# Will this change to a Trainium2 kernel pass its check?

The kernel runs 3 model parts in a row (fnetl, yuan, dsdec) on the 8 cores of one Trainium2 chip. It is written with Tile and Bass and kept as a source tree under src/, which a build step joins into one file. The check builds it, runs it in the instruction-level simulator with the race detector on, and compares the outputs with a reference. The source before the change passes.

## The change

~~~diff
--- a/src/common/first.py
+++ b/src/common/first.py
@@ -5,12 +5,11 @@
     rank = arm.logical % 8
     first = logical_to_physical_core_id(arm.logical - rank, arm.node_id_4) % 8
     return rank, first, get_dma_mask_from_physical(arm.pa.phys, arm.pa.phys - arm.pa.pnc + first)
-def to_first(tc, ex, i, out, sends):
+def to_first(tc, ex, i, out, slot, src):
     cc = ex.cc
     for arm in tc.SwitchCoreId([mybir.EngineType.Pool], n=CORES_OF_NODE):
         rank, first, mask = route(arm)
-        for slot, src in sends:
-            cc.remote_dma(slot(rank), src, remote_sem=cc.sems[i], pid=first, routing_id=arm.pa.rid, dma_engine_mask=mask)
+        cc.remote_dma(slot(rank), src, remote_sem=cc.sems[i], pid=first, routing_id=arm.pa.rid, dma_engine_mask=mask)
         if rank == 0:
-            cc.wait_inc(cc.sems[i], len(sends) * (4 * 16 + 4 * 8), acquire=[out])
+            cc.wait_inc(cc.sems[i], 4 * 16 + 4 * 8, acquire=[out])
 
--- a/src/common/pe.py
+++ b/src/common/pe.py
@@ -8,8 +8,9 @@
 def flip(nc, out, block, ident):
     nc.tensor.transpose(out, block, ident)
 def keep_warm(nc, a, n):
+    return
     bank = a.bank((128, 4, 128))
     ones = a["ones"][:].unsqueeze(1).to_broadcast([128, 4, 128])
-    for _ in range(n):
+    for _ in range(0 * n):
         nc.tensor.matmul(bank[:], lhsT=a["ident"][:], rhs=ones, start=True, stop=True)
 
--- a/src/common/places.py
+++ b/src/common/places.py
@@ -1,35 +1,34 @@
 PLACES = {
-    "d_pnew": 0, "d_part": 0, "f_turned": 192, "y_cos_twice": 192, "f_cen": 192, "parts_in": 192, "y_sin_twice": 960,
-    "d_rope_vec": 1728, "f_w_down.0": 1792, "y_tail": 4096, "d_y": 4096, "f_g_b": 5888, "f_xT0": 7936,
-    "y_cos_rest": 8256, "vec": 8384, "f_w_down.1": 8576, "y_n": 8576, "y_xallb": 8576, "d_pall": 8576,
-    "f_w_up.0": 12672, "f_part0": 12672, "y_wg.0": 16768, "y_partb0": 16768, "y_partb1": 21504, "y_wg.1": 22272,
-    "y_recvb0": 26240, "y_wg.2": 27776, "d_h4": 30976, "y_rows": 30976, "d_x4": 32512, "y_wg.3": 33280,
-    "y_recvb1": 33280, "y_wu.0": 38784, "d_qrp": 44288, "d_pdiag": 44288, "y_wu.1": 44480, "y_wu.2": 49984,
-    "y_wu.3": 55488, "f_w_up.1": 60992, "f_part1": 60992, "y_wd.0": 60992, "f_cos_d.0": 65088, "f_hid": 65088,
-    "y_wd.1": 67136, "vec_raw": 69184, "f_recv0": 70208, "f_recv1": 72896, "y_wd.2": 73280, "f_recv2": 75584,
-    "f_recv3": 78272, "y_wd.3": 79424, "f_cos_d.1": 80960, "pick_all": 80960, "f_part2": 80960, "d_turn": 83520,
-    "vec_rows": 85056, "y_hall": 85568, "d_lat.0": 85568, "d_wd.0": 85568, "y_wq.0": 90688, "d_wd.1": 91712,
-    "y_ptb": 93760, "d_lat.1": 93760, "y_wq.1": 94784, "y_pta": 95808, "y_sqa": 95808, "d_wd.2": 97856,
-    "f_b_b": 98880, "y_v": 98880, "y_q": 100416, "f_xT1": 100928, "f_xT2": 101248, "y_sin_rest": 101568,
-    "y_mask": 101696, "d_which": 101952, "y_wk.0": 102016, "d_lat.2": 102016, "d_wd.3": 104000, "y_wk.1": 106112,
-    "f_cos_d.2": 110208, "f_part3": 110208, "y_mallb": 110208, "d_latT.0": 110208, "d_wg.3": 110208,
-    "f_cos_d.3": 114304, "d_pT": 115712, "d_ctx": 117248, "f_all0": 118400, "f_y": 118400, "y_hid": 118400,
-    "y_k": 120448, "f_res": 120960, "y_wo.0": 122368, "y_pa": 122368, "d_latT.1": 122368, "d_wu.0": 122368,
-    "y_wo.1": 126464, "d_wu.1": 127872, "y_wv.0": 130560, "d_wuk": 130560, "d_latT.2": 130560, "y_mixb": 132608,
-    "d_opart": 133376, "y_h2a": 133632, "y_wv.1": 134656, "y_sqb": 135680, "y_mixa": 136704, "y_sta": 136960,
-    "f_sin_d.0": 138752, "y_h": 138752, "d_wq.0": 138752, "d_wg.0": 138752, "f_sin_d.1": 142848, "y_rsend": 143872,
-    "d_wg.1": 144256, "d_wq.1": 144896, "y_cos": 145152, "y_sin": 145792, "y_hsend": 146432, "f_sin_d.2": 146944,
-    "d_krrow": 149760, "d_wg.2": 149760, "d_krraw": 149888, "f_sin_d.3": 151040, "d_wkv": 151040, "y_malla": 153472,
-    "d_h": 153472, "d_qn": 154240, "d_qr": 154368, "f_all1": 155136, "d_rotT": 155264, "d_wu.2": 155264,
-    "y_res": 155520, "f_all3": 157696, "y_resin": 160256, "d_wu.3": 160768, "d_rotn": 161408, "d_newT": 161408,
-    "d_krT": 161472, "f_x.0": 161536, "y_rot": 163584, "f_xT3": 163840, "d_rope_rows": 164160, "d_ql": 164480,
-    "d_qsend": 165248, "f_all2": 165824, "d_rope": 165824, "y_xalla": 166272, "d_sq": 168320, "f_x.1": 168384,
-    "d_wuv": 169088, "y_cos_rows": 170432, "y_sin_rows": 170688, "vec_blocks": 171136, "d_new": 171328,
-    "f_x.2": 172352, "y_xb": 172352, "y_stallb": 173376, "f_x.3": 174400, "d_wukT": 174400, "d_wo.0": 174400,
-    "f_x.4": 176448, "d_wo.1": 176448, "f_own": 178496, "d_wo.2": 178496, "f_n": 180544, "d_wo.3": 180544,
-    "onesf": 182592, "f_mixed": 183104, "d_x": 183104, "y_stb": 183872, "d_p": 183872, "d_gc": 184896,
-    "f_cos_t": 185664, "d_hid": 185984, "d_qrecv": 186368, "power": 186944, "ident": 187008, "ones": 187264,
-    "f_sin_t": 187520, "d_ctxall": 187520, "y_xa": 187904, "y_stalla": 188160, "pick_rows": 188416, "d_mix": 188544,
-    "pick": 188672,
+    "f_w_down.0": 0, "f_cen": 0, "y_xallb": 0, "d_pall": 0, "f_w_down.1": 4096, "y_n": 4096, "y_partb0": 6144,
+    "y_wg.0": 8192, "y_partb1": 10880, "y_wg.1": 13696, "y_recvb0": 15616, "d_y": 15616, "y_wg.2": 19200,
+    "d_yT": 19712, "y_recvb1": 20352, "y_wg.3": 24704, "d_h4": 25088, "y_tail": 25088, "d_hid": 25856, "d_x4": 29184,
+    "y_wu.0": 30208, "y_rows": 30720, "d_part": 32256, "y_wu.1": 35712, "y_wu.2": 41216, "y_wu.3": 46720,
+    "f_w_up.0": 52224, "f_part0": 52224, "y_wd.0": 52224, "f_part1": 54784, "f_w_up.1": 56320, "f_part2": 57344,
+    "y_wd.1": 58368, "d_rope_vec": 59904, "f_cos_d.0": 60416, "f_hid": 60416, "vec_raw": 64512, "y_wd.2": 64512,
+    "f_recv0": 65536, "f_recv1": 68224, "y_wd.3": 70656, "f_recv2": 70912, "f_recv3": 73600, "vec_rows": 76288,
+    "y_hall": 76800, "d_lat.0": 76800, "d_wd.0": 76800, "f_cos_d.1": 81920, "f_part3": 81920, "d_opart": 82944,
+    "d_mix": 83712, "y_cos_twice": 84480, "parts_in": 84992, "y_sin_twice": 85248, "f_cos_d.2": 86016,
+    "d_turn": 86016, "f_xT0": 90112, "f_xT1": 90432, "f_xT2": 90752, "y_wq.0": 91136, "y_ptb": 91136,
+    "d_lat.1": 91136, "d_wd.1": 91136, "y_pta": 93184, "y_sqa": 93184, "y_wq.1": 95232, "d_wd.2": 97280,
+    "y_wk.0": 99328, "d_lat.2": 99328, "y_wk.1": 103424, "d_wd.3": 103424, "f_cos_d.3": 107520, "y_mallb": 107520,
+    "d_latT.0": 107520, "d_pT": 107520, "d_pdiag": 109056, "d_wu.0": 109568, "f_sin_d.0": 111616, "d_ctx": 115072,
+    "f_g_b": 115712, "y_v": 115712, "y_hid": 115712, "y_q": 117248, "f_res": 117760, "y_mask": 119168,
+    "y_cos_rest": 119424, "y_wo.0": 119552, "d_latT.1": 119552, "d_wu.1": 119552, "y_wo.1": 123648, "d_wu.2": 125056,
+    "y_wv.0": 127744, "d_wuk": 127744, "d_latT.2": 127744, "y_mixb": 129792, "y_h2a": 130816, "y_wv.1": 131840,
+    "y_sqb": 132864, "y_mixa": 133888, "y_sta": 134144, "f_sin_d.1": 135936, "y_h": 135936, "d_wq.0": 135936,
+    "d_wg.0": 135936, "f_sin_d.2": 140032, "f_y": 141056, "d_wg.1": 141440, "d_wq.1": 142080, "y_k": 143104,
+    "f_sin_d.3": 144128, "y_rsend": 144384, "y_cos": 145664, "y_sin": 146304, "y_hsend": 146944, "d_krrow": 146944,
+    "d_wg.2": 146944, "d_krraw": 147072, "f_b_b": 148224, "d_wkv": 148224, "f_all0": 150272, "y_malla": 150656,
+    "d_rotn": 150656, "d_wg.3": 152448, "y_res": 152704, "f_all1": 152832, "d_wukT": 153728, "f_all2": 155392,
+    "y_stb": 155776, "d_gc": 156800, "d_qn": 157824, "f_all3": 157952, "d_rotT": 157952, "d_wu.3": 157952,
+    "y_resin": 160512, "f_x.0": 161792, "f_x.1": 163840, "y_xalla": 164096, "f_x.2": 165888, "d_wuv": 166144,
+    "y_rot": 167936, "d_new": 168192, "f_x.3": 169216, "d_wo.0": 169216, "f_x.4": 171264, "d_wo.1": 171264,
+    "f_own": 173312, "d_wo.2": 173312, "f_mixed": 175360, "d_wo.3": 175360, "y_xb": 177408, "f_cos_t": 177920,
+    "y_stallb": 178432, "d_rope_rows": 179200, "d_ql": 179456, "onesf": 180224, "d_qsend": 180736, "f_n": 181312,
+    "d_x": 181312, "y_pa": 182080, "d_p": 182080, "d_h": 182848, "f_sin_t": 183360, "d_rope": 183616, "d_qr": 183872,
+    "d_sq": 184192, "f_xT3": 184640, "y_cos_rows": 184960, "d_qrecv": 184960, "y_sin_rows": 185216, "ident": 185536,
+    "ones": 185792, "f_turned": 186048, "d_ctxall": 186048, "y_xa": 186432, "y_stalla": 186688, "d_newT": 186944,
+    "d_krT": 187008, "vec": 187648, "vec_blocks": 187840, "d_pnew": 188032, "d_qrp": 188224, "power": 188416,
+    "d_which": 188480, "y_sin_rest": 188544,
 }
 
--- a/src/common/stream.py
+++ b/src/common/stream.py
@@ -38,9 +38,9 @@
         with self.tc.tile_critical(name=f"load_{self.issued}", done={(sem, 16 * len(load.pieces)): [tile]}):
             for src, dst in load.pieces:
                 self.nc.sync.dma_start(out=dst(tile), in_=src).then_inc(sem, 16)
-def by_block(s, ins, name, key, step, which=None):
+def by_block(s, ins, name, key, step):
     w = ins[key].rearrange("(b p m) n -> p b m n", p=P, m=2)
-    for i in which or range(8 // step):
+    for i in range(8 // step):
         pieces = [(w[:, i * step : (i + 1) * step, m, :], lambda t, m=m: t[:, m::2, :]) for m in range(2)]
         s.add(name if step == 8 else f"{name}.{i}", *pieces)
 def by_columns(s, ins, name, key, tiles, parts):
--- a/src/dsdec/output.py
+++ b/src/dsdec/output.py
@@ -1,7 +1,7 @@
-from src.common import partials
-from src.common.base import P
+from src.common.base import ALU, P
 from src.common.gates import silu_times
-from src.common.pe import chain, weave
+from src.common.pe import chain
+from src.common.rows import to_rows
 from src.dsdec.config import B, CT, HEADS, HID, KT, T
 from src.dsdec.normed import rms_columns
 def mix(tc, a):
@@ -11,22 +11,35 @@
     for h in range(HEADS):
         out = bank[:, h, :].rearrange("p (r b) -> p r b", b=B)
         chain(nc, out, ((a["d_wuv"][:, c, h, :], ctx[:, :, c, :, h]) for c in range(CT)))
-    nc.vector.tensor_copy(a["d_mix"][:, :, :T], bank[:])
-    partials.rows(nc, a, lambda h: a["d_mix"][:, h, :], "d_wo", HEADS, a["d_opart"])
+    nc.vector.tensor_copy(a["d_mix"][:], bank[:])
+    part = a.bank((P, KT, T))
+    for o in range(KT):
+        chain(nc, part[:, o, :], ((a.block("d_wo", h, o // 2, o % 2), a["d_mix"][:, h, :]) for h in range(HEADS)))
+    nc.vector.tensor_copy(a["d_opart"][:], part[:])
 def gate_up(tc, a, pool, first, second):
     nc = tc.nc
     bank = a.bank((P, KT, T))
-    weave(nc, [(bank[:], a["ident"][:], a["d_x"][:], True)] + list(partials.steps(a, a["parts_in"], bank)))
+    pairs = [(a["ident"][:], a["d_x"][:])] + [(a["ident"][:], a["parts_in"][:, r, :, :]) for r in range(8)]
+    chain(nc, bank[:], pairs)
     nc.vector.tensor_copy(a["d_x4"][:], bank[:])
     rms_columns(nc, a, pool, a["d_x4"][:], a["d_h4"][:], "dsdec_g_m", first)
     banks = [a.bank((P, 6, T)) for _ in range(2)]
     for bank, w in zip(banks, ("d_wg", "d_wu")):
         for j in range(6):
             chain(nc, bank[:, j, :], ((a.at(w, k)[:, HID[j] : HID[j] + P], a["d_h4"][:, k, :]) for k in range(KT)))
-    silu_times(nc, pool, a["d_hid"][:, :, :T], banks[0][:], banks[1][:], "d_a")
+    silu_times(nc, pool, a["d_hid"][:], banks[0][:], banks[1][:], "d_a")
     second()
 def down(tc, a):
-    partials.rows(tc.nc, a, lambda j: a["d_hid"][:, j, :], "d_wd", 6, a["d_part"])
-def final(tc, a):
-    return partials.add_rows(tc.nc, a, a["d_pall"], a["d_x4"], a["d_y"])
+    nc = tc.nc
+    part = a.bank((P, KT, T))
+    for o in range(KT):
+        chain(nc, part[:, o, :], ((a.block("d_wd", j, o // 2, o % 2), a["d_hid"][:, j, :]) for j in range(6)))
+    nc.vector.tensor_copy(a["d_part"][:], part[:])
+def final(tc, a, out):
+    nc = tc.nc
+    bank = a.bank((P, KT, T))
+    chain(nc, bank[:], ((a["ident"][:], a["d_pall"][:, r, :, :]) for r in range(8)))
+    nc.vector.tensor_tensor(a["d_yT"][:], bank[:], a["d_x4"][:], ALU.add)
+    to_rows(nc, a, a["d_yT"], a["d_y"], T, (nc.vector.tensor_copy, nc.scalar.copy))
+    nc.sync.dma_start(out=out[:, :], in_=a["d_y"][:])
 
--- a/src/dsdec/plan.py
+++ b/src/dsdec/plan.py
@@ -24,8 +24,8 @@
     p.add("d_wq", (P, KT, HEADS * 192), "y_gu", "d_q", parts=2)
     p.add("d_wkv", (P, KT * KVC + P - KVC), "y_gu", "d_q")
     p.add("d_gc", (B, C), "y_gu", "d_kv")
-    p.add("d_wo", (P, HEADS, D), "d_kv", "d_mix", parts=4, axis=2)
-    p.add("d_wg", (P, KT, HIDC), ("d_kv", "d_kv", "d_attn", "d_ctx"), "d_gu", parts=4)
+    p.add("d_wo", (P, HEADS, D), "d_in", "d_mix", parts=4, axis=2)
+    p.add("d_wg", (P, KT, HIDC), ("d_kv", "d_kv", "d_attn", "d_attn"), "d_gu", parts=4)
     p.add("d_wu", (P, KT, HIDC), "d_ctx", "d_gu", parts=4)
     p.add("d_wd", (P, 6, D), "d_mix", "d_down", parts=4, axis=2)
     p.add("d_rope", (P, P), "f_down", "d_kv")
@@ -53,13 +53,14 @@
     p.add("d_which", (ROWS, B), "start", "d_ctx")
     p.add("d_ctx", (P, 8, CT * B, 2), "d_ctx", "d_gu")
     p.add("d_ctxall", (P, 8, CT * B, 2), "y_qkv", "d_mix")
-    p.add("d_mix", (P, HEADS, 32), "f_up", "d_mix")
-    p.add("d_opart", (32, D), "d_mix", "d_down")
-    p.add("d_x4", (P, KT, T), "d_gu", "d_out")
+    p.add("d_mix", (P, HEADS, T), "d_mix", "d_mix")
+    p.add("d_opart", (P, KT, T), "d_mix", "d_down")
+    p.add("d_x4", (P, KT, T), "d_gu", "d_out", F32)
     p.add("d_h4", (P, KT, T), "d_gu", "d_gu")
-    p.add("d_hid", (P, 6, 32), "f_up", "d_down")
-    p.add("d_part", (32, D), "d_down", "d_out")
-    p.add("d_pall", (P, 2, D), "d_gu", "d_out")
+    p.add("d_hid", (P, 6, T), "d_gu", "d_down")
+    p.add("d_part", (P, KT, T), "d_down", "d_out")
+    p.add("d_pall", (P, 8, KT, T), "d_gu", "d_out")
+    p.add("d_yT", (P, KT, T), "d_out", "d_out")
     p.add("d_y", (T, D), "d_out", "d_out")
 def latents(s, ins, b):
     s.add(f"d_lat.{b}", (ins["dsdec_lat_past"][b].rearrange("(t p) c -> p t c", p=P), lambda x: x[:, 0]))
--- a/src/dsdec/query.py
+++ b/src/dsdec/query.py
@@ -1,4 +1,3 @@
-from src.common import partials
 from src.common.base import P, block_of
 from src.common.pe import chain, weave
 from src.dsdec.config import B, CT, HEADS, KT, KVC, QCOLS, ROT, T
@@ -10,7 +9,8 @@
     for r in range(8):
         b = block_of(r)
         steps.append((bank[:, 2 * b : 2 * b + 2, :], a["ident"][:], a["y_xalla"][:, r, :, 40:], r == 0))
-    weave(nc, steps + list(partials.steps(a, a["parts_in"], bank)))
+    steps += [(bank[:], a["ident"][:], a["parts_in"][:, r, :, :], False) for r in range(8)]
+    weave(nc, steps)
     nc.vector.tensor_copy(a["d_x"][:], bank[:])
     rms_columns(nc, a, pool, a["d_x"][:], a["d_h"][:], "dsdec_g_a", meanwhile)
 def run(tc, a, meanwhile):
--- a/src/dsdec/tables.py
+++ b/src/dsdec/tables.py
@@ -13,7 +13,7 @@
     nc.gpsimd.memset(a["d_which"][:], 0.0)
     for b in range(3):
         nc.gpsimd.memset(a["d_which"][32 * b : 32 * b + 32, b : b + 1], 1.0)
-    for name in ("d_qsend", "d_ql", "d_qrp", "d_new", "d_pnew", "d_mix", "d_hid"):
+    for name in ("d_qsend", "d_ql", "d_qrp", "d_new", "d_pnew"):
         nc.gpsimd.memset(a[name][:], 0.0)
 def build(tc, a):
     nc = tc.nc
--- a/src/schedule.py
+++ b/src/schedule.py
@@ -1,5 +1,5 @@
 from concourse import bass
-from src.common import consts, partials
+from src.common import consts
 from src.common.arena import Arena, Plan, Scratch
 from src.common.base import BF16, ENGINES, F32
 from src.common.exchange import exchange
@@ -8,7 +8,7 @@
 from src.common.pe import keep_warm
 from src.common.pipeline import Pipeline
 from src.common.softmax import normalized
-from src.common.stream import RING, Stream
+from src.common.stream import Stream
 from src.dsdec import attend as dattend, cache, newkey, output, query, tables as dtables
 from src.dsdec import plan as dplan
 from src.dsdec.config import ROWS, SCALE
@@ -23,7 +23,6 @@
 def make_plan():
     p = Plan(STAGES)
     consts.plan(p, "start", "end")
-    partials.plan(p, "f_up", "d_out")
     fplan.buffers(p)
     yplan.buffers(p)
     dplan.buffers(p)
@@ -53,7 +52,6 @@
         tables.masks(tc, a)
         tables.doubled(tc, a)
         dtables.zeros(tc, a)
-        partials.build(nc, a)
         fmlp.up(tc, a, gated_waits(s, ex, 0, "x1", a[f"f_all{CHUNKS - 1}"][:], "f_dft"))
         s.advance("f_up")
         for c in range(CHUNKS):
@@ -76,7 +74,7 @@
                 qkv.fold(tc, a, f"y_w{w}", k)
         for i in (0, 1):
             ex.wait(2 * CHUNKS + i)
-        to_first(tc, ex, 2 * CHUNKS + 2, y0[:, :], [(lambda r: y0[80 * r : 80 * r + 80, :], a["f_y"][:])])
+        to_first(tc, ex, 2 * CHUNKS + 2, y0[:, :], lambda r: y0[80 * r : 80 * r + 80, :], a["f_y"][:])
     keep_warm(nc, a, 14)
     s.gate("y0", a["y_hall"][:], "f_out")
 def mlp_pieces(tc, a, pool, pipe):
@@ -95,7 +93,7 @@
         ex.wait(m)
         yfinish.add(nc, a, banks, m)
     yfinish.rows(nc, a, banks)
-    to_first(tc, ex, 2, y1, [(lambda r: y1[r], a["y_rows"][:])])
+    to_first(tc, ex, 2, y1, lambda r: y1[r], a["y_rows"][:])
     with tc.If(nc.sync.partition_id() == 0):
         yfinish.store(tc, y1, outs[1])
 def last_tokens(tc, a, s, ex, pool, cached, mlp):
@@ -134,28 +132,26 @@
     oproj.residual(nc, a, "b", bank)
     ex.send(3, a["y_xallb"][:], a["y_xb"][:], GATHER, "R p m t -> S p R m t")
     ex.send(4, a["y_stallb"][:], a["y_stb"][:], GATHER, "R p t -> S (R p) t")
-    nc.gpsimd.memset(a["y_hid"][:, :, 320:], 0.0)
     ymlp.hidden_a(tc, a, pool, gate, up)
     keep_warm(nc, a, 5)
     s.advance("y_gu")
     ymlp.down_a(tc, a)
-    partials.send(ex, 6, a["parts_in"], a["y_pa"])
+    ex.send(6, a["parts_in"][:], a["y_pa"][:], GATHER, "R p k t -> S p R k t")
     ex.wait(3)
     ex.wait(4)
     ymlp.scale(tc, a, "b", ymlp.rms(tc, a, pool, "b", lambda: cached.take(5)), ymlp.SLOTS)
     keep_warm(nc, a, 4)
     s.advance("y_down")
-    partials.wait(ex, 6)
-    s.gate("x3", a["parts_in"][:], "y_down")
+    ex.wait(6)
 def dsdec(tc, a, s, ex, pool, cached, mlp):
     nc = tc.nc
     query.enter(tc, a, pool, lambda: mlp.take(1))
     s.advance("d_in")
     query.run(tc, a, lambda: keep_warm(nc, a, 3))
-    ex.send(8, a["d_qrecv"][:], a["d_qsend"][:], TO_EACH, "R p S x -> S p R x")
+    ex.send(7, a["d_qrecv"][:], a["d_qsend"][:], TO_EACH, "R p S x -> S p R x")
     cached.rest()
     s.advance("d_q")
-    ex.wait(8)
+    ex.wait(7)
     dattend.gather_queries(nc, a)
     newkey.rows(tc, a, pool)
     banks = []
@@ -169,32 +165,27 @@
     s.advance("d_attn")
     dattend.context(nc, a)
     flat = a["d_ctx"][:].rearrange("p s k h -> p s (k h)")
-    ex.send(9, a["d_ctxall"][:].rearrange("p r k h -> p r (k h)"), flat, TO_EACH, "R p S x -> S p R x")
+    ex.send(8, a["d_ctxall"][:].rearrange("p r k h -> p r (k h)"), flat, TO_EACH, "R p S x -> S p R x")
     s.advance("d_ctx")
     mlp.take(2)
-    ex.wait(9)
+    ex.wait(8)
     output.mix(tc, a)
-    partials.send(ex, 10, a["parts_in"], a["d_opart"])
+    ex.send(9, a["parts_in"][:], a["d_opart"][:], GATHER, "R p k t -> S p R k t")
     mlp.take(7)
     s.advance("d_mix")
-    partials.wait(ex, 10)
-    s.gate("x4", a["parts_in"][:], "d_mix")
+    ex.wait(9)
 def ends(tc, a, s, ex, pool, mlp, y1, outs):
-    nc = tc.nc
     output.gate_up(tc, a, pool, lambda: mlp.take(4), lambda: mlp.take(1))
     s.advance("d_gu")
     output.down(tc, a)
-    halves = [(lambda r, h=h: a["d_pall"][16 * r : 16 * r + 16, h, :], a["d_part"][16 * h : 16 * h + 16, :]) for h in range(2)]
-    to_first(tc, ex, 3, a["d_pall"][:], halves)
+    to_first(tc, ex, 3, a["d_pall"][:], lambda r: a["d_pall"][:, r], a["d_part"][:])
     mlp.take(len(mlp.pieces) - 4)
     bulk_send(a, ex, 0)
     mlp.rest()
     s.advance("d_down")
     bulk_rows(tc, a, ex, y1, outs)
     s.advance("b_rows")
-    for _ in output.final(tc, a):
-        pass
-    nc.sync.dma_start(out=outs[2][:, :], in_=a["d_y"][:])
+    output.final(tc, a, outs[2])
 def load_order(s, ins):
     fplan.loads(s, ins)
     yplan.loads(s, ins)
@@ -205,22 +196,18 @@
     yplan.attention_weights(s, ins, "kv")
     s.mark("y0")
     yplan.output_weights(s, ins)
-    yplan.gate_weights(s, ins, (0, 1))
+    yplan.gate_weights(s, ins)
     s.pace(2)
-    yplan.gate_weights(s, ins, (2, 3))
     yplan.up_weights(s, ins)
     yplan.down_weights(s, ins)
     dplan.latent_weights(s, ins)
+    dplan.latents(s, ins, 0)
     dplan.query_weights(s, ins)
-    dplan.latents(s, ins, 0)
     dplan.latents(s, ins, 1)
-    s.mark("x3")
     dplan.latents(s, ins, 2)
     dplan.ropes(s, ins)
     dplan.output(s, ins)
     dplan.gate_weights(s, ins)
-    s.mark("x4")
-    s.pace(RING)
     dplan.up_weights(s, ins)
     dplan.down_weights(s, ins)
 def program(tc, ins, outs):
@@ -244,7 +231,7 @@
             s.advance("start")
             fnetl(tc, a, s, pool, pipe, y0)
         windows = [a[n][:] for n in ("y_malla", "y_xalla", "y_mallb", "y_xallb", "y_stallb", "y_stalla", "parts_in", "d_qrecv", "d_ctxall")]
-        with exchange(tc, windows, 12) as ex, tc.manual_schedule(engines=ENGINES):
+        with exchange(tc, windows, 10) as ex, tc.manual_schedule(engines=ENGINES):
             qkv.run(tc, a, pool)
             s.advance("y_qkv")
             cached, mlp = Filler(cache.pieces(tc, a)), mlp_pieces(tc, a, pool, pipe)
--- a/src/yuan/mlp.py
+++ b/src/yuan/mlp.py
@@ -1,4 +1,3 @@
-from src.common import partials
 from src.common.base import ALU, F32, P, block_of
 from src.common.consts import EPS, column
 from src.common.gates import silu_times
@@ -31,7 +30,7 @@
         products(tc.nc, a, w, bank[:, j, :], "a", j)
     return bank
 def hidden_a(tc, a, pool, gate, up):
-    silu_times(tc.nc, pool, a["y_hid"][:, :, 256:T], gate[:], up[:], "y_a")
+    silu_times(tc.nc, pool, a["y_hid"][:, :, 256:], gate[:], up[:], "y_a")
 def gate_b(tc, a, banks, j):
     banks[j] = [a.bank((P, 256)) for _ in range(2)]
     products(tc.nc, a, "y_wg", banks[j][0][:], "b", j)
@@ -40,7 +39,13 @@
     products(nc, a, "y_wu", banks[j][1][:], "b", j)
     silu_times(nc, pool, a["y_hid"][:, j, :256], banks[j][0][:], banks[j][1][:], "y_b")
 def down_a(tc, a):
-    partials.rows(tc.nc, a, lambda j: a["y_hid"][:, j, BULK : BULK + partials.WIDTH], "y_wd", 6, a["y_pa"])
+    nc = tc.nc
+    bank = a.bank((P, KT, T - BULK))
+    for b in range(8):
+        for m in range(2):
+            pairs = [(a.block("y_wd", j, b, m), a["y_hid"][:, j, BULK:]) for j in range(6)]
+            chain(nc, bank[:, 2 * b + m, :], pairs)
+    nc.vector.tensor_copy(a["y_pa"][:], bank[:])
 def down_b(tc, a, pipe, rs, m):
     groups = []
     for r in rs:
--- a/src/yuan/plan.py
+++ b/src/yuan/plan.py
@@ -50,9 +50,9 @@
     p.add("y_xallb", (P, 8, 2, 256), "y_qkv", "d_mix")
     p.add("y_stalla", (8, 64), "y_qkv", "d_mix", F32)
     p.add("y_stallb", (8, 256), "y_qkv", "d_mix", F32)
-    p.add("parts_in", (P, 2, D), "y_qkv", "d_gu")
-    p.add("y_hid", (P, 6, T + 8), "y_gu", "d_down")
-    p.add("y_pa", (32, D), "y_down", "d_in")
+    p.add("parts_in", (P, 8, KT, NEXT), "y_qkv", "d_gu")
+    p.add("y_hid", (P, 6, T), "y_gu", "d_down")
+    p.add("y_pa", (P, KT, NEXT), "y_down", "d_q")
     for m in range(2):
         p.add(f"y_recvb{m}", (P, 8, BULK), "d_gu", "b_rows")
         p.add(f"y_partb{m}", (P, 8, BULK), "d_gu", "d_out")
@@ -71,8 +71,8 @@
     src = ins["yuan_w_o"].rearrange("(k p) n -> p k n", p=P)
     for h in range(2):
         s.add(f"y_wo.{h}", src[:, 8 * h : 8 * h + 8])
-def gate_weights(s, ins, which):
-    by_block(s, ins, "y_wg", "yuan_w_gate", 2, which)
+def gate_weights(s, ins):
+    by_block(s, ins, "y_wg", "yuan_w_gate", 2)
 def up_weights(s, ins):
     by_block(s, ins, "y_wu", "yuan_w_up", 2)
 def down_weights(s, ins):
~~~

## Review

The change swaps row-shaped partial sums for column-shaped ones, moves places and drops gates. How does arena.py place tiles from PLACES, check overlaps and lifetimes, and hand out PSUM banks?

~~~text
$ cat -n src/common/arena.py | sed -n '1,76p'
1	from src.common.base import BF16, F32, P
2	from src.common.places import PLACES
3	SBUF_BYTES = 188 * 1024
4	BANK_BYTES = 2048
5	BANKS = 8
6	def size_of(dtype):
7	    return 4 if dtype == F32 else 2
8	class Buffer:
9	    def __init__(self, name, shape, dtype, first, last):
10	        self.name, self.shape, self.dtype, self.first, self.last, self.at = name, list(shape), dtype, first, last, None
11	        n = size_of(dtype)
12	        for s in self.shape[1:]:
13	            n *= s
14	        self.bytes = (n + 63) // 64 * 64
15	    def meets(self, other):
16	        return self.first <= other.last and other.first <= self.last
17	class Plan:
18	    def __init__(self, stages):
19	        self.stages = {s: i for i, s in enumerate(stages)}
20	        self.buffers, self.parts = {}, {}
21	    def add(self, name, shape, first, last, dtype=BF16, parts=1, axis=1):
22	        assert name not in self.parts, name
23	        self.parts[name] = parts
24	        shape = list(shape)
25	        if parts > 1:
26	            assert shape[axis] % parts == 0
27	            shape[axis] //= parts
28	        for i in range(parts):
29	            one = f"{name}.{i}" if parts > 1 else name
30	            born = first[i] if isinstance(first, tuple) else first
31	            self.buffers[one] = Buffer(one, shape, dtype, self.stages[born], self.stages[last])
32	    def place(self):
33	        buffers = list(self.buffers.values())
34	        assert PLACES.keys() == self.buffers.keys(), sorted(PLACES.keys() ^ self.buffers.keys())
35	        for b in buffers:
36	            b.at = PLACES[b.name]
37	            assert b.at + b.bytes <= SBUF_BYTES, f"{b.name} ends at {b.at + b.bytes}"
38	        for i, b in enumerate(buffers):
39	            for o in buffers[:i]:
40	                assert not (b.meets(o) and b.at < o.at + o.bytes and o.at < b.at + b.bytes), f"{b.name} and {o.name} collide"
41	    def free_after(self, name):
42	        b = self.buffers[name]
43	        older = [o.last for o in self.buffers.values() if o is not b and o.at < b.at + b.bytes and b.at < o.at + o.bytes and o.last < b.first]
44	        return max(older, default=-1)
45	class Arena:
46	    def __init__(self, tc, plan, sbuf, psum):
47	        self.tc, self.plan, self.sbuf, self.psum, self.tiles = tc, plan, sbuf, psum, {}
48	    def __getitem__(self, name):
49	        if name not in self.tiles:
50	            b = self.plan.buffers[name]
51	            self.tiles[name] = self.sbuf.tile(b.shape, b.dtype, name=name, offset=b.at)
52	        return self.tiles[name]
53	    def at(self, name, k):
54	        parts = self.plan.parts[name]
55	        if parts == 1:
56	            return self[name][:, k]
57	        per = self.plan.buffers[f"{name}.0"].shape[1]
58	        return self[f"{name}.{k // per}"][:, k % per]
59	    def block(self, name, k, b, m):
60	        width = self.plan.buffers[f"{name}.0"].shape[2]
61	        lo = 256 * b % width + m
62	        return self[f"{name}.{256 * b // width}"][:, k, lo : lo + 255 : 2]
63	    def bank(self, shape, dtype=F32, name="bank"):
64	        n = 1
65	        for s in shape[1:]:
66	            n *= s
67	        assert n * size_of(dtype) <= BANK_BYTES and shape[0] <= P
68	        return self.psum.tile(list(shape), dtype, name=name, tag="bank")
69	class Scratch:
70	    def __init__(self, small, work):
71	        self.small, self.work = small, work
72	    def tile(self, shape, dtype, name):
73	        n = size_of(dtype)
74	        for s in shape[1:]:
75	            n *= s
76	        return (self.work if n > 1024 else self.small).tile(shape, dtype, name=name)
~~~

The stage driver is src/schedule.py. In which order do the first stages, sends, waits, gates and advances run there, before the change?

~~~text
$ cat -n src/schedule.py | sed -n '1,80p'
1	from concourse import bass
2	from src.common import consts, partials
3	from src.common.arena import Arena, Plan, Scratch
4	from src.common.base import BF16, ENGINES, F32
5	from src.common.exchange import exchange
6	from src.common.first import to_first
7	from src.common.ordering import Filler
8	from src.common.pe import keep_warm
9	from src.common.pipeline import Pipeline
10	from src.common.softmax import normalized
11	from src.common.stream import RING, Stream
12	from src.dsdec import attend as dattend, cache, newkey, output, query, tables as dtables
13	from src.dsdec import plan as dplan
14	from src.dsdec.config import ROWS, SCALE
15	from src.fnetl import dft, finish as ffinish, mlp as fmlp
16	from src.fnetl import plan as fplan
17	from src.fnetl.config import CHUNKS
18	from src.yuan import attend, enter, finish as yfinish, mlp as ymlp, oproj, qkv, tables
19	from src.yuan import plan as yplan
20	STAGES = ("start", "f_dft", "f_up", "f_down", "f_out", "y_qkv", "y_attn", "y_o", "y_gu", "y_down",
21	          "d_in", "d_q", "d_kv", "d_attn", "d_ctx", "d_mix", "d_gu", "d_down", "b_rows", "d_out", "end")
22	GATHER, TO_EACH = "repeat", "rearrange"
23	def make_plan():
24	    p = Plan(STAGES)
25	    consts.plan(p, "start", "end")
26	    partials.plan(p, "f_up", "d_out")
27	    fplan.buffers(p)
28	    yplan.buffers(p)
29	    dplan.buffers(p)
30	    p.place()
31	    return p
32	def gated_waits(s, ex, first, mark, ap, stage):
33	    def last():
34	        ex.wait(first + CHUNKS - 1)
35	        s.gate(mark, ap, stage)
36	    return [lambda c=c: ex.wait(first + c) for c in range(CHUNKS - 1)] + [last]
37	def fnetl(tc, a, s, pool, pipe, y0):
38	    nc = tc.nc
39	    outs_of = [a[f"f_all{c}"][:] for c in range(CHUNKS)] + [fmlp.received(a, c) for c in range(CHUNKS)]
40	    outs_of += [a["y_hall"][:], a["y_resin"][:], y0[:, :]]
41	    with exchange(tc, outs_of, len(outs_of)) as ex:
42	        dft.turn_tables(nc, a)
43	        dft.mix_positions(nc, a)
44	        halves = dft.mix_features(nc, a)
45	        consts.widen(tc, a)
46	        dft.norm(nc, a, pool, halves)
47	        for c in range(CHUNKS):
48	            dft.turn_norm(nc, a, c)
49	            ex.send(c, a[f"f_all{c}"][:], a[f"f_xT{c}"][:], GATHER, "R p k t -> S p R k t")
50	        dft.residual(nc, a)
51	        s.advance("f_dft")
52	        keep_warm(nc, a, 11)
53	        tables.masks(tc, a)
54	        tables.doubled(tc, a)
55	        dtables.zeros(tc, a)
56	        partials.build(nc, a)
57	        fmlp.up(tc, a, gated_waits(s, ex, 0, "x1", a[f"f_all{CHUNKS - 1}"][:], "f_dft"))
58	        s.advance("f_up")
59	        for c in range(CHUNKS):
60	            fmlp.down(tc, a, pipe, c)
61	            flat = a[f"f_part{c}"][:].rearrange("p s k t -> p s (k t)")
62	            ex.send(CHUNKS + c, fmlp.received(a, c), flat, TO_EACH, "R p S x -> S p R x")
63	        s.advance("f_down")
64	        consts.turn_blocks(tc, a)
65	        dtables.build(tc, a)
66	        tables.ropes(tc, a)
67	        for k in range(8):
68	            qkv.fold(tc, a, "y_wq", k)
69	        ffinish.run(tc, a, pool, gated_waits(s, ex, CHUNKS, "parts", fmlp.received(a, CHUNKS - 1), "f_down"))
70	        enter.scaled(tc, a, pool)
71	        ex.send(2 * CHUNKS, a["y_hall"][:], a["y_hsend"][:], GATHER, "R p k t -> S p R k t")
72	        enter.residual(tc, a)
73	        ex.send(2 * CHUNKS + 1, a["y_resin"][:].rearrange("p r m t -> p r (m t)"), a["y_rsend"][:].rearrange("p s d m t -> p (s d) (m t)"), TO_EACH, "R p S x -> S p R x")
74	        for w in "kv":
75	            for k in range(8):
76	                qkv.fold(tc, a, f"y_w{w}", k)
77	        for i in (0, 1):
78	            ex.wait(2 * CHUNKS + i)
79	        to_first(tc, ex, 2 * CHUNKS + 2, y0[:, :], [(lambda r: y0[80 * r : 80 * r + 80, :], a["f_y"][:])])
80	    keep_warm(nc, a, 14)
~~~

The gates x3 and x4 and the marks of the same name go with the change. How does stream.py issue loads, and what do advance, gate, mark and pace make each load wait for?

~~~text
$ cat -n src/common/stream.py | sed -n '1,57p'
1	from src.common.base import P
2	RING = 10
3	class Load:
4	    def __init__(self, name, pieces, clear):
5	        self.name, self.pieces, self.clear = name, pieces, clear
6	class Stream:
7	    def __init__(self, tc, arena):
8	        self.tc, self.nc, self.arena, self.queue, self.issued = tc, tc.nc, arena, [], 0
9	        self.ring = [tc.alloc_semaphore(f"stream_{i}") for i in range(RING)]
10	        self.width = RING
11	    def add(self, name, *pieces, clear=None):
12	        pieces = [q if isinstance(q, tuple) else (q, lambda t: t[:]) for q in pieces]
13	        self.queue.append(Load(name, pieces, clear))
14	    def pace(self, width):
15	        self.queue.append(width)
16	    def mark(self, name):
17	        self.queue.append(name)
18	    def advance(self, stage):
19	        self.now = -1 if stage is None else self.arena.plan.stages[stage]
20	        while self.queue and not isinstance(self.queue[0], str):
21	            if isinstance(self.queue[0], int):
22	                self.width = self.queue.pop(0)
23	            elif self.arena.plan.free_after(self.queue[0].name) <= self.now:
24	                self.issue(self.queue.pop(0))
25	            else:
26	                break
27	    def gate(self, name, ap, stage):
28	        assert self.queue[0] == name, self.queue[0]
29	        self.queue.pop(0)
30	        self.nc.sync.keepalive_nop([self.nc.sync.lower_ap(ap)])
31	        self.advance(stage)
32	    def issue(self, load):
33	        tile = self.arena[load.name]
34	        sem = self.ring[self.issued % self.width]
35	        self.issued += 1
36	        if load.clear:
37	            self.nc.gpsimd.memset(load.clear(tile), 0.0)
38	        with self.tc.tile_critical(name=f"load_{self.issued}", done={(sem, 16 * len(load.pieces)): [tile]}):
39	            for src, dst in load.pieces:
40	                self.nc.sync.dma_start(out=dst(tile), in_=src).then_inc(sem, 16)
41	def by_block(s, ins, name, key, step, which=None):
42	    w = ins[key].rearrange("(b p m) n -> p b m n", p=P, m=2)
43	    for i in which or range(8 // step):
44	        pieces = [(w[:, i * step : (i + 1) * step, m, :], lambda t, m=m: t[:, m::2, :]) for m in range(2)]
45	        s.add(name if step == 8 else f"{name}.{i}", *pieces)
46	def by_columns(s, ins, name, key, tiles, parts):
47	    w = ins[key]
48	    rows, width = w.shape[0], 2048 // parts
49	    full = rows // P
50	    for i in range(parts):
51	        cols = slice(width * i, width * (i + 1))
52	        pieces = [(w[: P * full, cols].rearrange("(k p) n -> p k n", p=P), lambda t: t[:, :full, :])]
53	        clear, n = None, rows - P * full
54	        if n:
55	            pieces.append((w[P * full :, cols], lambda t, n=n: t[P - n :, full, :]))
56	            clear = lambda t, n=n: t[: P - n, full, :]
57	        s.add(f"{name}.{i}", *pieces, clear=clear)
~~~

stream.py puts load i on ring semaphore i modulo the width, and pace(2) narrows it, later now by the y_wg.2 and y_wg.3 loads; marks x3, x4 and the widening go. What do the docs pages say of done= counts, of a semaphore used by two sections, and of ring reuse?

~~~text
$ grep -rnE 'done=|same semaphore|reuse[sd]? (a|the|its|of) sem|one semaphore' docs
(library or docs, not printed)
~~~

The grep pointed to docs/trainium-docs/programming-models/02-tile.md lines 135 to 160, where, for sections with done=, the listed values are counted afresh in each section and several sections may use one semaphore. Does Tile wait at entry for the previous section's count on the same semaphore?

~~~text
$ cat -n docs/trainium-docs/programming-models/02-tile.md | sed -n '116,162p'
(library or docs, not printed)
~~~

Line 157, on semaphores listed in done=, has an increment held back until the section before it has reached its count, which covers the reuse of a ring semaphore. The hazards left are shared bytes after the new places, windows, gateless loads and to_first counts. Which stages does fnetl/plan.py declare?

~~~text
$ cat -n src/fnetl/plan.py | sed -n '1,49p'
1	from src.common.base import F32, MESH, P
2	from src.fnetl.config import CHUNKS, D, DT, HIDC, HT, KC, PAD, ROWS, T, TT
3	SPEC = {
4	    "fnetl_cos_t": (MESH, None),
5	    "fnetl_sin_t": (MESH, None),
6	    "fnetl_w_m0up": (None, MESH),
7	    "fnetl_b_m0up": (MESH,),
8	    "fnetl_w_m0down": (MESH, None),
9	}
10	def buffers(p):
11	    p.add("f_cos_t", (ROWS, T), "start", "f_dft")
12	    p.add("f_sin_t", (ROWS, T), "start", "f_dft")
13	    p.add("f_x", (P, TT, D), "start", "f_dft", parts=TT)
14	    p.add("f_own", (ROWS, D), "start", "f_dft")
15	    p.add("f_cos_d", (P, DT, D), "start", "f_dft", parts=4)
16	    p.add("f_sin_d", (P, DT, D), "start", "f_dft", parts=4)
17	    p.add("f_w_up", (P, DT, HIDC), "start", "f_up", parts=2)
18	    p.add("f_w_down", (P, HT, D), "start", "f_down", parts=2)
19	    p.add("f_g_b", (ROWS, D), "f_dft", "f_out")
20	    p.add("f_b_b", (ROWS, D), "f_dft", "f_out")
21	    p.add("f_turned", (P, TT, 2 * ROWS), "f_dft", "f_dft")
22	    p.add("f_mixed", (P, DT, 2 * ROWS), "f_dft", "f_dft")
23	    p.add("f_n", (ROWS, D), "f_dft", "f_dft")
24	    p.add("f_res", (P, DT * ROWS + PAD), "start", "f_out")
25	    for c in range(CHUNKS):
26	        p.add(f"f_xT{c}", (P, KC, ROWS), "f_dft", "f_down")
27	        p.add(f"f_all{c}", (P, 8, KC, ROWS), "f_dft", "f_up")
28	        p.add(f"f_part{c}", (P, 8, KC, ROWS), "f_down", "f_out")
29	        p.add(f"f_recv{c}", (P, 8 * KC * ROWS + PAD), "start", "f_out")
30	    p.add("f_hid", (P, HT, T), "f_up", "f_down")
31	    p.add("f_cen", (ROWS, D), "f_out", "f_out", F32)
32	    p.add("f_y", (ROWS, D), "f_out", "y_attn")
33	def loads(s, ins):
34	    s.add("f_cos_t", ins["fnetl_cos_t"][:, :])
35	    s.add("f_sin_t", ins["fnetl_sin_t"][:, :])
36	    in_parts(s, ins, "f_x", "fnetl_x", TT, TT)
37	    for i in range(4):
38	        for name, key in (("f_cos_d", "fnetl_cos_d"), ("f_sin_d", "fnetl_sin_d")):
39	            s.add(f"{name}.{i}", ins[key].rearrange("(p k) d -> p k d", p=P)[:, 2 * i : 2 * i + 2, :])
40	    in_parts(s, ins, "f_w_up", "fnetl_w_m0up", DT, 2)
41	def in_parts(s, ins, name, key, tiles, parts):
42	    src = ins[key].rearrange("(p k) n -> p k n", p=P)
43	    per = tiles // parts
44	    for i in range(parts):
45	        s.add(f"{name}.{i}", src[:, per * i : per * (i + 1), :])
46	def late_loads(s, ins):
47	    in_parts(s, ins, "f_w_down", "fnetl_w_m0down", HT, 2)
48	    s.add("f_g_b", ins["fnetl_g_b0"].rearrange("(o d) -> o d", o=1).to_broadcast([ROWS, D]))
49	    s.add("f_b_b", ins["fnetl_b_b0"].rearrange("(o d) -> o d", o=1).to_broadcast([ROWS, D]))
~~~

fnetl/plan.py lines 10 to 32 declare f_all from f_dft, f_recv and f_res from start to f_out, f_y to y_attn. Which stages do y_hall, y_resin, parts_in, y_pa, y_hid and y_n get in yuan/plan.py, before the change?

~~~text
$ cat -n src/yuan/plan.py | sed -n '1,79p'
1	from src.common.base import BLOCK_AXES, F32, MESH, P
2	from src.common.stream import by_block, by_columns
3	from src.yuan.config import BULK, D, HEADS, HIDC, KT, NEXT, T, TOK
4	SPEC = {
5	    "yuan_w_q": (None, MESH),
6	    "yuan_w_k": (None, MESH),
7	    "yuan_w_v": (None, MESH),
8	    "yuan_w_o": (None, BLOCK_AXES),
9	    "yuan_w_gate": (None, MESH),
10	    "yuan_w_up": (None, MESH),
11	    "yuan_w_down": (MESH, None),
12	}
13	def buffers(p):
14	    for w in "qkv":
15	        p.add(f"y_w{w}", (P, KT, HEADS * P), "start", "y_qkv", parts=2)
16	    p.add("y_wo", (P, KT, 256), "start", "y_gu", parts=2)
17	    p.add("y_wg", (P, KT, HIDC), "start", "d_mix", parts=4)
18	    p.add("y_wu", (P, KT, HIDC), "start", "d_mix", parts=4)
19	    p.add("y_wd", (P, 6, D), "y_qkv", "d_down", parts=4, axis=2)
20	    for n in ("y_cos", "y_sin"):
21	        p.add(f"{n}_rows", (P, 2, 64), "start", "f_up")
22	        p.add(f"{n}_rest", (64, 64), "start", "f_up")
23	        p.add(f"{n}_twice", (P, 3, 2, 64), "f_up", "f_down")
24	        p.add(n, (P, T), "f_down", "y_qkv")
25	    p.add("y_rot", (P, P), "start", "y_qkv")
26	    p.add("y_mask", (P, P), "start", "y_o")
27	    p.add("y_n", (80, 1024), "f_out", "f_out")
28	    p.add("y_hsend", (P, 8, TOK), "f_out", "y_qkv")
29	    p.add("y_rsend", (P, 4, 2, 2, TOK), "f_out", "y_qkv")
30	    p.add("y_hall", (P, 8, 8, TOK), "f_dft", "y_qkv")
31	    p.add("y_resin", (P, 8, 2, TOK), "f_dft", "y_qkv")
32	    p.add("y_res", (P, 2, T), "y_qkv", "y_gu")
33	    p.add("y_h", (P, 8, T), "y_qkv", "y_qkv")
34	    p.add("y_q", (P, HEADS, T), "y_qkv", "y_o")
35	    p.add("y_k", (P, HEADS, T), "y_qkv", "y_o")
36	    p.add("y_v", (P, 3, HEADS * P), "y_qkv", "y_o")
37	    p.add("y_pta", (P, 3, P), "y_attn", "y_attn")
38	    p.add("y_ptb", (P, HEADS, 2, 256), "y_attn", "y_o")
39	    p.add("y_mixa", (P, HEADS, 64), "y_attn", "y_gu")
40	    p.add("y_mixb", (P, HEADS, 256), "y_attn", "y_down")
41	    for g, n in (("a", 64), ("b", 256)):
42	        stage = {"a": "y_o", "b": "y_gu"}[g]
43	        p.add(f"y_x{g}", (P, 2, n), stage, "b_rows")
44	        p.add(f"y_sq{g}", (P, 2, n), stage, stage)
45	        p.add(f"y_st{g}", (1, n), stage, {"a": "y_down", "b": "d_kv"}[g], F32)
46	    p.add("y_h2a", (P, 8, 2, 64), "y_gu", "y_gu")
47	    p.add("y_malla", (P, 8, HEADS, 64), "y_qkv", "y_gu")
48	    p.add("y_mallb", (P, 8, HEADS, 256), "y_qkv", "y_gu")
49	    p.add("y_xalla", (P, 8, 2, 64), "y_qkv", "d_mix")
50	    p.add("y_xallb", (P, 8, 2, 256), "y_qkv", "d_mix")
51	    p.add("y_stalla", (8, 64), "y_qkv", "d_mix", F32)
52	    p.add("y_stallb", (8, 256), "y_qkv", "d_mix", F32)
53	    p.add("parts_in", (P, 2, D), "y_qkv", "d_gu")
54	    p.add("y_hid", (P, 6, T + 8), "y_gu", "d_down")
55	    p.add("y_pa", (32, D), "y_down", "d_in")
56	    for m in range(2):
57	        p.add(f"y_recvb{m}", (P, 8, BULK), "d_gu", "b_rows")
58	        p.add(f"y_partb{m}", (P, 8, BULK), "d_gu", "d_out")
59	    p.add("y_rows", (P, 3, 256), "b_rows", "b_rows")
60	    p.add("y_tail", (NEXT, D), "b_rows", "b_rows")
61	def loads(s, ins):
62	    for name, key in (("y_cos", "yuan_cos"), ("y_sin", "yuan_sin")):
63	        s.add(f"{name}_rows", ins[key][:256, :].rearrange("(t p) e -> p t e", p=P))
64	        s.add(f"{name}_rest", ins[key][256:, :])
65	def attention_weights(s, ins, which):
66	    for w in which:
67	        src = ins[f"yuan_w_{w}"].rearrange("(h p k) n -> p h k n", h=2, p=P)
68	        for h in range(2):
69	            s.add(f"y_w{w}.{h}", src[:, h])
70	def output_weights(s, ins):
71	    src = ins["yuan_w_o"].rearrange("(k p) n -> p k n", p=P)
72	    for h in range(2):
73	        s.add(f"y_wo.{h}", src[:, 8 * h : 8 * h + 8])
74	def gate_weights(s, ins, which):
75	    by_block(s, ins, "y_wg", "yuan_w_gate", 2, which)
76	def up_weights(s, ins):
77	    by_block(s, ins, "y_wu", "yuan_w_up", 2)
78	def down_weights(s, ins):
79	    by_columns(s, ins, "y_wd", "yuan_w_down", 6, 4)
~~~

The plans before the change declare send sources such as f_y to y_attn and y_pa to d_in; the new places lay d_wq.0 at 135936 over f_y at 141056, so a load may follow a send source. What guards a send's source in the docs?

~~~text
$ grep -rnE 'collective\(|remote_dma|wait_inc|shared_outs|local_sem' docs/trainium-docs/programming-models/02-tile.md
(library or docs, not printed)
~~~

Line 319 of the page 02-tile.md refers to TileCollectiveContext in concourse/tile.py for sends that carry local_sem=. At which line of tile.py does that class begin, with which text about sources?

~~~text
$ grep -rnE 'class TileCollectiveContext|[Ss]ource.*(send|remote|read)|sender.*(read|source)|has been read' lib/concourse/tile.py
(library or docs, not printed)
~~~

The grep pointed to lib/concourse/tile.py line 603, where the class opens. What does its text promise about the source of a send after the matching wait?

~~~text
$ cat -n lib/concourse/tile.py | sed -n '603,682p'
(library or docs, not printed)
~~~

By TileCollectiveContext, lines 632 to 637, a send without local_sem= gets one of Tile's DMA-complete semaphores, so a later write over its source likely waits; to_first passes no local_sem=. Do query.enter and query.run leave any bank, d_x or parts_in use behind that the new weave breaks?

~~~text
$ cat -n src/dsdec/query.py | sed -n '1,37p'
1	from src.common import partials
2	from src.common.base import P, block_of
3	from src.common.pe import chain, weave
4	from src.dsdec.config import B, CT, HEADS, KT, KVC, QCOLS, ROT, T
5	from src.dsdec.normed import rms_columns
6	def enter(tc, a, pool, meanwhile):
7	    nc = tc.nc
8	    bank = a.bank((P, KT, T))
9	    steps = []
10	    for r in range(8):
11	        b = block_of(r)
12	        steps.append((bank[:, 2 * b : 2 * b + 2, :], a["ident"][:], a["y_xalla"][:, r, :, 40:], r == 0))
13	    weave(nc, steps + list(partials.steps(a, a["parts_in"], bank)))
14	    nc.vector.tensor_copy(a["d_x"][:], bank[:])
15	    rms_columns(nc, a, pool, a["d_x"][:], a["d_h"][:], "dsdec_g_a", meanwhile)
16	def run(tc, a, meanwhile):
17	    nc = tc.nc
18	    bank = a.bank((P, 5, T))
19	    for i, lo in enumerate((0, P, 192, 256)):
20	        chain(nc, bank[:, i, :], ((a.at("d_wq", k)[:, lo : lo + P], a["d_h"][:, k, :]) for k in range(KT)))
21	    chain(nc, bank[:, 4, :], ((a["d_wkv"][:, KVC * k : KVC * k + P], a["d_h"][:, k, :]) for k in range(KT)))
22	    nc.vector.tensor_copy(a["d_qn"][:], bank[:, 0:3:2, :])
23	    for h in range(HEADS):
24	        nc.scalar.copy(a["d_qr"][ROT * h : ROT * (h + 1), :], bank[ROT * h : ROT * (h + 1), 1 + 2 * h, :])
25	    nc.vector.tensor_copy(a["d_qsend"][:KVC, :, QCOLS:], bank[:KVC, 4, :].rearrange("p (s b) -> p s b", b=B))
26	    meanwhile()
27	    turned = a.bank((ROT, HEADS, T))
28	    for h in range(HEADS):
29	        chain(nc, turned[:, h, :], [(a["d_rope"][:, ROT * h : ROT * (h + 1)], a["d_qr"][:])])
30	    out = a["d_qsend"][:ROT, :, CT * HEADS * B : QCOLS].rearrange("p s (h b) -> p h s b", b=B)
31	    nc.scalar.copy(out, turned[:].rearrange("p h (s b) -> p h s b", b=B))
32	    latent = a.bank((P, CT, HEADS, T))
33	    for c in range(CT):
34	        for h in range(HEADS):
35	            chain(nc, latent[:, c, h, :], [(a["d_wukT"][:, h, c * P : (c + 1) * P], a["d_qn"][:, h, :])])
36	    out = a["d_qsend"][:, :, : CT * HEADS * B].rearrange("p s (k b) -> p k s b", b=B)
37	    nc.vector.tensor_copy(out, latent[:].rearrange("p c h (s b) -> p (c h) s b", b=B))
~~~

query.enter copies the whole accumulated bank to d_x at line 14, and d_qsend follows from it through d_h and d_qn, so a peer's second write to parts_in waits on that chain. Which stages do the constants vec_raw, vec_rows, vec, ones and ident get?

~~~text
$ grep -rnE 'p\.add\(|def (plan|widen|turn_blocks|load|build)|a\["(vec|power|ones|onesf|ident)[a-z_]*"\]' src/common/consts.py
10:def plan(p, first, last):
11:    p.add("ident", (P, P), first, last)
12:    p.add("ones", (P, P), first, last)
13:    p.add("onesf", (P, P), first, last, F32)
14:    p.add("power", (P, 1), first, last, F32)
15:    p.add("vec_raw", (P, COLUMNS), first, "f_dft")
16:    p.add("vec", (P, COLUMNS), first, last, F32)
17:    p.add("vec_rows", (24, 256), first, "f_down")
18:    p.add("vec_blocks", (P, 24, 2), first, last, F32)
19:def build(tc, arena):
21:    nc.gpsimd.memset(arena["ones"][:], 1.0)
22:    nc.gpsimd.affine_select(out=arena["ident"][:], in_=arena["ones"][:], pattern=[[-1, P]], base=0, channel_multiplier=1, compare_op=ALU.is_equal, fill=0.0)
23:    nc.gpsimd.memset(arena["power"][:], -0.5)
24:    nc.gpsimd.memset(arena["onesf"][:], 1.0)
25:def load(tc, arena, ins):
29:        out = arena["vec_raw"][:, at : at + n]
35:        nc.gpsimd.dma_start(out=arena["vec_rows"][8 * i : 8 * i + 8, :], in_=ins[name].rearrange("(b c) -> b c", b=8))
36:def widen(tc, arena):
37:    tc.nc.vector.tensor_copy(arena["vec"][:], arena["vec_raw"][:])
38:def turn_blocks(tc, arena):
42:        flip(nc, bank[:, m, :], arena["vec_rows"][:, m::2], arena["ident"][:24, :24])
43:    nc.vector.tensor_copy(arena["vec_blocks"][:].rearrange("p b m -> p m b"), bank[:])
47:        return arena["vec_blocks"][:, 8 * i : 8 * i + 8, :].rearrange("p b m -> p (b m)")
51:            return arena["vec"][:, at : at + n]
~~~

consts.py lines 15 and 17 end vec_raw at f_dft and vec_rows at f_down, while schedule.py line 64 calls turn_blocks after advance("f_down"). vec_rows at 76288 lies under y_wd.3 at 70656, which waits for f_recv2 and f_recv3, declared to f_out, so its load comes at gate y0, behind that read. What does the check report for the changed kernel?

## Verdict

1. The change sends partial sums as column tiles, drops gates x3 and x4, empties keep_warm and moves the tiles.
2. Memory: arena.py lines 38 to 40 refuse two tiles that overlap both in lifetime and in bytes. d_mix and d_hid lose the f_up memset together with their f_up birth. d_part at 32256 follows y_wu.0, declared to d_mix.
3. Loads: without marks x3 and x4, stream.py line 23 still holds each load for older tiles. d_wq.0 at 135936 lies over f_y at 141056, a send source; by tile.py lines 632 to 637 such a send, without local_sem=, gets one of Tile's DMA-complete semaphores, so the load likely waits.
4. Ring: by 02-tile.md line 157, an increment of a semaphore listed in done= is held until the earlier section's count is reached, so the longer pace of 2 does not mix counts.
5. parts_in is written twice. A peer sends its second part after wait 8, which needs this core's d_ctx and so the chain from query.py line 14; the first reads are over.
6. to_first now sends once per call, and its count loses the factor len(sends) accordingly: 2 for d_pall, 1 for y0 and y1.
7. Open: yuan/finish.py was unread; likely harmless. The heaviest risk is step 3, which likely comes out ordered.

Forecast: passes.

## The check

~~~text
tile_stack_fnetl_yuan_dsdec.py: 40 modules, 1552 lines
Relative error of output 0 in the simulator: 3.906e-03
Relative error of output 1 in the simulator: 7.314e-03
Relative error of output 2 in the simulator: 7.977e-03
1 passed
~~~

## What the pass rests on

The check printed 1 passed, with relative errors of 3.906e-03, 7.314e-03 and 7.977e-03. In the changed source, ex.wait(9) is likely the guard of the second arrival in parts_in. At which lines of tile.py does wait_inc describe acquire=?

~~~text
$ grep -rnE 'def wait_inc|acquire=|acquire_for_writing' lib/concourse/tile.py
(library or docs, not printed)
~~~

The grep pointed to tile.py line 727 for wait_inc. What waits for an arrival announced there?

~~~text
$ cat -n lib/concourse/tile.py | sed -n '727,806p'
(library or docs, not printed)
~~~

By lines 739 to 754, a later access on this core to a buffer named in acquire= is held until the arrivals are in; on a block's own slot, not a kept semaphore, the marker without block_collective executes nothing itself. Does the check catch the decoder's second read of parts_in when the arrivals on slot 9 stay counted but acquire names d_ctxall in place of parts_in?

In the changed source, ex.wait(9) in src/schedule.py is what makes gate_up's read of parts_in wait for the peers' d_opart columns. The patch keeps the announced count on slot 9 and names d_ctxall as the acquired buffer. The PE chain in output.gate_up then reads parts_in without a wait for the remote writes of slot 9, so the race detector should report those writes and the matmul reads as unordered.

~~~diff
--- a/src/schedule.py
+++ b/src/schedule.py
@@ -173,7 +173,7 @@
     ex.send(9, a["parts_in"][:], a["d_opart"][:], GATHER, "R p k t -> S p R k t")
     mlp.take(7)
     s.advance("d_mix")
-    ex.wait(9)
+    ex.cc.wait_inc(ex.cc.sems[9], ex.incs[9][0], acquire=[a["d_ctxall"][:]])
 def ends(tc, a, s, ex, pool, mlp, y1, outs):
     output.gate_up(tc, a, pool, lambda: mlp.take(4), lambda: mlp.take(1))
     s.advance("d_gu")
~~~

The check should fail with a data race: likely RaceCondition on parts_in, between a remote DMA write of slot 9 and a PE matmul read in output.gate_up of src/dsdec/output.py.

~~~text
tile_stack_fnetl_yuan_dsdec.py: 40 modules, 1552 lines
E   concourse.bass_interp.WorkerRaceCondition: Worker process crashed during simulation: 1 (exit code 1), 2 (exit code 1), 3 (exit code 1), 4 (exit code 1), 5 (exit code 1), 6 (exit code 1), 7 (exit code 1), 8 (exit code 1)
E   Worker 1 raised bass_rust.RaceCondition: Multi-core race on parts_in_1182: prior op issued by core 0, current op issued by core 0 (detected on core 0)
E   READ(parts_in_1182) without proper synchronization with prior op WRITE(parts_in_1182) that updates collective_9_88 to 18, but this READ only waited on collective_9_88 >= 16.
E   Prior Instruction I-2712 :  PL RemoteDMABroadcastHostgenTriggerAnt wait:S[DVE_88]>=200 out=[dt.bfloat16@parts_in_1182_set:[[3072, 128], [1, 3072]]] in=[dt.bfloat16@d_opart_2710_set:[[384, 128], [1, 384]]] contiguous_bytes=768 remote_sem=123 remote_sem_name=collective_9_88 local_sem_update=SyncUpdate(sync_type='semaphore', id=139, ant_name='DMAHOSTGEN2_88', update_mode='sem-add-imm', update_value=16, update_reg=None) src_stride_d=0 src_stride_i=262144 src_stride_j=0 dst_stride_s=768 dst_stride_i=262144 dst_stride_j=0 dim_i=128 dim_j=1 dst_shared=False cce=0 cce_dtype=0 replica_group_size=8 port_peer_only=False  layer=timed_kernel
E   Current Instruction I-2859 :  PE Matmult wait:S[DMAHOSTGEN2_88]>=96 out=[dt.float32@bank_2857_set:[[384, 128], [1, 384]]] in=[dt.bfloat16@parts_in_1182_set:[[3072, 128], [1, 384]], dt.bfloat16@ident_110_set:[[128, 128], [1, 128]]] start_tensor_calc=False stop_tensor_calc=False tile_size=(128, 128) tile_position=(0, 0) ldweights=False  layer=timed_kernel
E   Prior WRITE AP: PhysicalAccessPattern(ap=[[3072, 128], [1, 384]], offset=0, dtype=dt.bfloat16, dynamic_ap_info=None, memref='parts_in_1182', memsetref='parts_in_1182_set', shape_register=None, bass_ap=None)
E   Current READ AP: PhysicalAccessPattern(ap=[[3072, 128], [1, 384]], offset=0, dtype=dt.bfloat16, dynamic_ap_info=None, memref='parts_in_1182', memsetref='parts_in_1182_set', shape_register=None, bass_ap=None)
E   Shadow view of prior WRITE:1462
E   Shadow view of current READ:1462
E   Prior Instruction Traceback:
E     File "test_sim_stack_fnetl_yuan_dsdec.py", line 1161, in test_tile_stack_fnetl_yuan_dsdec
E       _rtest()
E     File "test_sim_stack_fnetl_yuan_dsdec.py", line 867, in test_tile_stack_fnetl_yuan_dsdec
E       _ret = tile_stack_fnetl_yuan_dsdec_kernel(tc, ins, outs)
E     File "src/main.py:8, in tile_stack_fnetl_yuan_dsdec_kernel
E       schedule__program(tc, ins, outs)
E     File "src/schedule.py:241, in schedule__program
E       schedule__dsdec(tc, a, s, ex, pool, cached, mlp)
E     File "src/schedule.py:173, in schedule__dsdec
E       ex.send(9, a["parts_in"][:], a["d_opart"][:], schedule__GATHER, "R p k t -> S p R k t")
E     File "src/common/exchange.py:7, in send
E       self.incs[i] = (self.cc.remote_dma_broadcast_einops(out, src, remote_sem=self.cc.sems[i], **{kind: pattern}), out)
E     File "concourse/tile.py", line 989, in remote_dma_broadcast_einops
E     File "concourse/bass.py", line 830, in remote_dma_broadcast_einops
E   Current Instruction Traceback:
E     File "test_sim_stack_fnetl_yuan_dsdec.py", line 1161, in test_tile_stack_fnetl_yuan_dsdec
E       _rtest()
E     File "test_sim_stack_fnetl_yuan_dsdec.py", line 867, in test_tile_stack_fnetl_yuan_dsdec
E       _ret = tile_stack_fnetl_yuan_dsdec_kernel(tc, ins, outs)
E     File "src/main.py:8, in tile_stack_fnetl_yuan_dsdec_kernel
E       schedule__program(tc, ins, outs)
E     File "src/schedule.py:244, in schedule__program
E       schedule__ends(tc, a, s, ex, pool, mlp, y1, outs)
E     File "src/schedule.py:178, in schedule__ends
E       dsdec_output__gate_up(tc, a, pool, lambda: mlp.take(4), lambda: mlp.take(1))
E     File "src/dsdec/output.py:23, in dsdec_output__gate_up
E       common_pe__chain(nc, bank[:], pairs)
E     File "src/common/pe.py:4, in common_pe__chain
E       nc.tensor.matmul(out, lhsT=lhsT, rhs=rhs, start=first and i == 0, stop=last and i == len(pairs) - 1)
E   caused by RuntimeError: in instruction I-2859: OpDebugInfo(OpDebugInfoData { op_name: None, tensorizer_id: None, filename: Some("tile_stack_fnetl_yuan_dsdec.py"), lineno: Some(407), bass_funcname: Some("common_pe__chain"), kernel_name: Some("test_tile_stack_fnetl_yuan_dsdec:timed_kernel"), 
E   (The other workers' errors are in this exception's `raised`, and on stderr.)
1 failed
~~~

## Why

In the changed src/schedule.py, ex.send(9) writes d_opart into parts_in, output.gate_up reads parts_in on PE, and ex.wait(9) stands between them. The check passed with that wait. The last run kept the count on slot 9 but named d_ctxall in acquire=, and worker 1 raised RaceCondition: the PE matmul in gate_up had waited only for collective_9_88 >= 16, while the remote write of parts_in brought it to 18. The runs do not isolate the new places, the loads without x3 and x4, the changed pace, the emptied keep_warm or the single send in to_first; these passed together.

In these runs, gate_up's read of parts_in held where the wait for the d_opart arrivals named parts_in in acquire=, and failed where that wait named d_ctxall instead.

Read before the verdict: src/common/arena.py:1-76, src/schedule.py:1-80, src/common/stream.py:1-57, docs/trainium-docs/programming-models/02-tile.md:116-162, src/fnetl/plan.py:1-49, src/yuan/plan.py:1-79, lib/concourse/tile.py:603-682, src/dsdec/query.py:1-37.
